# Will this change to a Trainium2 kernel pass its check?

The kernel runs 3 model parts in a row (siglip, confl, internlm) on the 8 cores of one Trainium2 chip. It is written with Tile and Bass and kept as a source tree under src/, which a build step joins into one file. The check builds it, runs it in the instruction-level simulator with the race detector on, and compares the outputs with a reference. The source before the change passes.

## The change

~~~diff
--- a/src/common/attn.py
+++ b/src/common/attn.py
@@ -75,7 +75,8 @@
         (ss, 8): aps(*tensors["qk"]) + banks(e, *SCORES), (tt, 8): aps(P, e.c.ident_b) + banks(e, 2, 3),
         (mx, 8): aps(tensors["small"]) + banks(e, *SCORES), (pp, 8): aps(P, tensors["small"]) + banks(e, *SCORES),
         (ev, 8 - len(by_act)): aps(PT) + banks(e, 2, 3), (ea, len(by_act)): aps(PT) + banks(e, 2, 3),
-        (mo, 4 * len(groups)): aps(tensors["small"], *tensors["send"]) + banks(e, 4, 5, 6, 7),
+        (mo, 4 * len(groups)): aps(*tensors["send"]),
+        (mo, 4 * len(groups) + 1): aps(tensors["small"]) + banks(e, 4, 5, 6, 7),
         **tensors["fill"],
     }
     with e.tc.tile_critical(done=done):
@@ -103,4 +104,6 @@
         empty(7)
         mix(1)
         finish(1)
+        nc.vector.wait_ge(mo, 4 * len(groups))
+        nc.vector.nop().then_inc(mo, 1)
 
--- a/src/common/ffn.py
+++ b/src/common/ffn.py
@@ -36,7 +36,8 @@
         bank = [(0 if i % 2 else 5) + j for j in range(n)]
         done = {
             (pe, n): aps(w, *hid) + banks(e, *bank),
-            (dv, (n + 1) // 2): aps(piece) + banks(e, *bank[0::2]), (ac, n // 2): aps(piece) + banks(e, *bank[1::2]),
+            (dv, (n + 1) // 2): aps(piece), (ac, n // 2): aps(piece),
+            (dv, (n + 1) // 2 + 1): banks(e, *bank[0::2]), (ac, n // 2 + 1): banks(e, *bank[1::2]),
         }
         with e.tc.tile_critical(done=done):
             for j in range(n):
@@ -51,6 +52,9 @@
                     nc.vector.wait_ge(pe, j + 1)
                     nc.vector.tensor_copy(dst, src).then_inc(dv, 1)
                 m += 1
+            for engine, sem, last in ((nc.vector, dv, (n + 1) // 2), (nc.scalar, ac, n // 2)):
+                engine.wait_ge(sem, last)
+                engine.nop().then_inc(sem, 1)
         e.X.claim(f"recv{i}")
         e.X.scatter(recv[i][:], piece[:])
 def total(e, recv, scale, xb, outs, used):
--- a/src/common/norm.py
+++ b/src/common/norm.py
@@ -73,8 +73,8 @@
     mean, var = A.f32(bank[0], W), A.f32(bank[1], W)
     done = {
         (pe, 1): aps(c.ones_b, *used["x"]) + banks(e, bank[0]), (pe, 2): aps(used["sq"], c.ones_b) + banks(e, bank[1], spare),
-        (dv, 1): aps(outs[0]), (dv, 2): aps(outs[1], *used["x"]) + banks(e, bank[0]), (dv, 3): aps(c.rs),
-        (ac, 3): aps(used["sq"], c.eps, c.rs) + banks(e, bank[1]), (ac, 4): aps(c.scrap),
+        (dv, 1): aps(outs[0]), (dv, 2): aps(outs[1]), (dv, 3): aps(c.rs), (dv, 4): aps(*used["x"]) + banks(e, bank[0]),
+        (ac, 3): aps(c.rs), (ac, 4): aps(used["sq"], c.eps, c.scrap) + banks(e, bank[1]),
     }
     with e.tc.tile_critical(done=done):
         for k in range(K):
@@ -94,5 +94,6 @@
         nc.scalar.activation(c.rs[:, 0:W], var, AF.Sqrt, bias=c.eps[:, eps : eps + 1], scale=1.0 / D).then_inc(ac, 1)
         nc.vector.wait_ge(ac, 3)
         nc.vector.reciprocal(c.rs[:, 0:W], c.rs[:, 0:W]).then_inc(dv, 1)
+        nc.vector.nop().then_inc(dv, 1)
         table(e, after).then_inc(ac, 1)
 
--- a/src/common/order.py
+++ b/src/common/order.py
@@ -19,6 +19,9 @@
         return self.n
     def at(self, n=None):
         return (self.sem, self.n if n is None else n)
+    def behind(self, engine):
+        engine.wait_ge(self.sem, self.n)
+        return self(engine.nop())
 def counts(e, *names):
     return [Count(e.sem[n]) for n in names]
 def table(e, func):
--- a/src/common/proj.py
+++ b/src/common/proj.py
@@ -48,10 +48,12 @@
         nc.vector.tensor_tensor(out[:, k0 : k0 + n, :], ps, bias[:, k0 : k0 + n].unsqueeze(2).to_broadcast([128, n, W]), OP.add)
 def back(e, src, K, W, out, bank, used):
     nc, c, A = e.nc, e.c, e.A
-    pe, ac = sems(e, "pe", "ac")
+    pe, dv, ac = sems(e, "pe", "dv", "ac")
     groups = [(k, min(8, K - k)) for k in range(0, K, 8)]
-    cut, n = K * 64, 1 + len(groups)
-    done = {(pe, len(groups)): aps(used["src"], c.ident_b) + banks(e, *bank), (ac, n): aps(used["out"]) + banks(e, *bank)}
+    cut, n = K * 64, len(groups)
+    done = {
+        (pe, len(groups)): aps(used["src"], c.ident_b) + banks(e, *bank), (dv, 1): aps(used["out"]), (ac, n): aps(used["out"]) + banks(e, *bank),
+    }
     with e.tc.tile_critical(done=done):
         for g, (k0, size) in enumerate(groups):
             ps = A.bf(bank[g], size, 128)[0:W]
@@ -61,7 +63,9 @@
             flat, first = ps.rearrange("p k f -> p (k f)"), k0 * 128
             nc.scalar.wait_ge(pe, g + 1)
             if g == 0:
-                nc.scalar.copy(out[0:W, :], flat[:, 0:cut]).then_inc(ac, 1)
+                nc.vector.wait_ge(pe, 1)
+                nc.vector.tensor_copy(out[0:W, :], flat[:, 0:cut]).then_inc(dv, 1)
+                nc.scalar.wait_ge(dv, 1)
             lo = max(first, cut)
             nc.scalar.copy(out[64 : 64 + W, lo - cut : first + size * 128 - cut], flat[:, lo - first :]).then_inc(ac, 1)
 def store(e, out, every, queue="sync"):
--- a/src/confl/last.py
+++ b/src/confl/last.py
@@ -164,11 +164,11 @@
         nc.vector.wait_ge(dv.sem, scaled)
         nc.vector.wait_ge(dv.sem, dv(nc.vector.tensor_tensor(s.cgz[:], s.cgz[:], over(rs, K, N16), OP.mult)))
         dv(nc.vector.tensor_tensor(s.yz[:], s.cgz[:], spread(vec(s, "b_out"), N16), OP.add))
-        done[dv.at()] = aps(s.xz, s.cenz, s.cgz, s.yz, c.rs, s.cols) + banks(e, 3, 4)
+        done[dv.at()] = aps(s.yz)
         done[ac.at()] = aps(s.cenz, s.sqz, c.rs, c.eps) + banks(e, 4)
         piece.empty(dv, ac, (1,))
         done[pe.at()] = aps(s.f2down, *s.hid, s.xmz, s.sqz, c.ident_b, c.ones_b) + banks(e, 0, 1, 2, 3, 4)
-        done[dv.at()] = piece.used()
+        done[dv.at()] = piece.used() + aps(s.xz, s.cenz, s.cgz, c.rs, s.cols) + banks(e, 3, 4)
         done[ac.at()] = piece.used()
     e.X.gather(s.zall[:], s.yz[:].rearrange("p m t -> p (m t)"), hold=True)
     piece.scatter()
--- a/src/internlm/attn.py
+++ b/src/internlm/attn.py
@@ -69,11 +69,11 @@
         nc.scalar.wait_ge(pe.sem, pe(part(64, B)))
         done[pe.at()] = aps(s.pb, s.vb, s.pdiag, s.PT, *s.V, c.ident_b) + banks(e, 0, 3)
         ac(nc.scalar.copy(s.mixT[:], ps.rearrange("p g b -> p (g b)")))
-        done[ac.at()] = aps(s.mixT) + banks(e, 0)
+        done[ac.at()] = aps(s.mixT)
         other.variance()
         other.out(0)
         other.out(1)
         for count, used in other.used().items():
-            done[count.at()] = used
+            done[count.at()] = used + (banks(e, 0) if count is ac else [])
     e.X.gather(s.mall[:], s.mixT[:])
 
--- a/src/schedule.py
+++ b/src/schedule.py
@@ -63,12 +63,13 @@
     cf_proj.window(e)
     cache.turn_keys(e, range(0, 2))
     sg_ffn.turned(e)
+    keep_warm(e, 5, 6)
     arrived(hold=True)
     sg_ffn.send(e)
     cf_proj.project(e)
     e.stream.after(e.cf.mixr)
+    cache.load_keys(e, range(4, 8))
     cf_load.weights_ffn2(e)
-    cache.load_keys(e, range(4, 8))
     sg_ffn.store(e)
     cf_qkv.release(e)
     conv.gate(e)
@@ -96,9 +97,10 @@
     il_qkv.qkv(e)
     il_attn.scores(e, lambda: last.sums(e))
     il_attn.mix(e, last.Norm)
-    il_out.rows(e)
+    keep_warm(e, 6, 6)
     cf_out.turned(e)
     cf_out.send(e)
+    il_out.rows(e)
     il_out.store_rows(e)
     cf_out.store(e)
     il_out.output(e)
--- a/src/siglip/qkv.py
+++ b/src/siglip/qkv.py
@@ -22,35 +22,37 @@
             if k // 2 % 2:
                 nc.scalar.wait_ge(pe.sem, pairs[k // 2])
                 emptied[k] = (ac.sem, ac(nc.scalar.activation(s.hT[:, k, :], src, AF.Identity, bias=b, scale=g)))
-                listed(ac, s.hT[:], *banks(e, k // 2))
+                listed(ac, *banks(e, k // 2))
             else:
                 nc.vector.wait_ge(pe.sem, pairs[k // 2])
                 emptied[k] = (dv.sem, dv(nc.vector.tensor_scalar(s.hT[:, k, :], src, g, b, op0=OP.mult, op1=OP.add)))
-                listed(dv, s.hT[:], *banks(e, k // 2))
-        listed(dv, s.ga[:])
-        listed(ac, *aps(s.ga, s.xn))
+                listed(dv, *banks(e, k // 2))
+        listed(dv, *aps(s.ga, s.hT))
+        listed(ac, *aps(s.ga, s.xn, s.hT), *banks(e, 5))
         nc.vector.wait_ge(pe.sem, rows)
         nc.vector.wait_ge(dv.sem, dv(nc.vector.tensor_copy(s.cols[:, 0:72], A.bf(7, 72))))
         cols = dv(nc.vector.tensor_scalar(s.cols[:, 68:70], s.cols[:, 68:70], SCALE, None, op0=OP.mult))
+        listed(dv, *aps(s.cols), *banks(e, 6))
         def part(bank, j, h, k):
             return nc.tensor.matmul(A.f32(bank, 512)[0:DH], lhsT=s.wqkv[:, j, k, h * DH : (h + 1) * DH], rhs=s.hT[:, k, :], start=k == ORDER[0], stop=k == ORDER[-1])
         for k in ORDER:
             nc.tensor.wait_ge(*emptied[k])
             q0, k0 = part(5, 0, 0, k), part(6, 1, 0, k)
         q0, k0 = pe(q0), pe(k0)
+        listed(pe, *aps(s.wqkv, s.hT, s.xn, s.rows, c.ident_b, c.ones_b), *banks(e, 0, 1, 2, 3, 4, 5, 6))
         nc.tensor.wait_ge(dv.sem, cols)
         for k in ORDER:
             q1 = part(7, 0, 1, k)
         q1 = pe(q1)
-        listed(pe, *aps(s.wqkv, s.hT, s.xn, s.rows, c.ident_b, c.ones_b), *banks(e, 0, 1, 2, 3, 4, 5, 6, 7))
+        listed(pe, *banks(e, 7))
         nc.vector.wait_ge(pe.sem, k0)
         dv(nc.vector.tensor_scalar(s.k0[0:DH, :], A.f32(6, 512)[0:DH], s.cols[0:DH, 70:71], None, op0=OP.add))
-        listed(dv, *aps(s.cols, s.k0), *banks(e, 6, 7))
+        listed(dv, s.k0[:])
         nc.scalar.wait_ge(dv.sem, cols)
         for i, (bank, at) in enumerate(((5, q0), (7, q1))):
             nc.scalar.wait_ge(pe.sem, at)
             out = (s.q0, s.q1)[i]
             ac(nc.scalar.activation(out[0:DH, :], A.f32(bank, 512)[0:DH], AF.Identity, bias=s.cols[0:DH, 68 + i : 69 + i], scale=SCALE))
-            listed(ac, *aps(out), *banks(e, bank))
-        listed(ac, s.cols[:])
+            listed(ac, out[:])
+        listed(ac, *banks(e, 7))
 
~~~

## Review

The change edits src/common/norm.py and adds a count that ends on a nop. Which instructions raise dv and ac, and which of them read the banks, sq, eps and x?

~~~text
$ cat -n src/common/norm.py | sed -n '40,100p'
40	            nc.vector.scalar_tensor_tensor(cen[:, a:b, :], over(mean, b - a, W), -1.0 / D, x[:, a:b, :], op0=OP.mult, op1=OP.add).then_inc(dv, 1)
41	            nc.scalar.wait_ge(dv, i + 1)
42	            nc.scalar.activation(sq[:, a:b, :], cen[:, a:b, :], AF.Square).then_inc(ac, 1)
43	            nc.tensor.wait_ge(ac, i + 1)
44	            for k in range(a, b):
45	                op = nc.tensor.matmul(var, lhsT=c.ones_b[:], rhs=sq[:, k, :], start=k == 0, stop=k == K - 1)
46	        op.then_inc(pe, 1)
47	        if spare is not None:
48	            busy(e, spare, 8).then_inc(pe, 1)
49	        nc.scalar.wait_ge(pe, 2)
50	        nc.scalar.activation(rs, var, AF.Sqrt, bias=c.eps[:, eps : eps + 1], scale=1.0 / D).then_inc(ac, 1)
51	        nc.vector.wait_ge(ac, 3)
52	        nc.vector.reciprocal(rs, rs).then_inc(dv, 1)
53	        n, m = 3, 3
54	        for i, (a, b) in enumerate(half):
55	            nc.vector.wait_ge(dv, 3)
56	            nc.vector.tensor_tensor(cb[:, a:b, :], cen[:, a:b, :], over(rs, b - a, W), OP.mult).then_inc(dv, 1)
57	            n += 1
58	            nc.vector.wait_ge(dv, n)
59	            if not dve_only:
60	                nc.scalar.wait_ge(dv, n)
61	            for k in range(a, b):
62	                o, g, bb = outs[i][:, k - a, :], gain[:, k : k + 1], bias[:, k : k + 1]
63	                if k - a < on_dve[i]:
64	                    nc.vector.tensor_scalar(o, cb[:, k, :], g, bb, op0=OP.mult, op1=OP.add).then_inc(dv, 1)
65	                else:
66	                    nc.scalar.activation(o, cb[:, k, :], AF.Identity, bias=bb, scale=g).then_inc(ac, 1)
67	            n += on_dve[i]
68	        table(e, after).then_inc(ac, 1)
69	def center(e, x, xm, K, W, eps, outs, sq, bank, used, after, spare):
70	    nc, c, A = e.nc, e.c, e.A
71	    pe, dv, ac = sems(e, "pe", "dv", "ac")
72	    D, cut = K * 128, K // 2
73	    mean, var = A.f32(bank[0], W), A.f32(bank[1], W)
74	    done = {
75	        (pe, 1): aps(c.ones_b, *used["x"]) + banks(e, bank[0]), (pe, 2): aps(used["sq"], c.ones_b) + banks(e, bank[1], spare),
76	        (dv, 1): aps(outs[0]), (dv, 2): aps(outs[1], *used["x"]) + banks(e, bank[0]), (dv, 3): aps(c.rs),
77	        (ac, 3): aps(used["sq"], c.eps, c.rs) + banks(e, bank[1]), (ac, 4): aps(c.scrap),
78	    }
79	    with e.tc.tile_critical(done=done):
80	        for k in range(K):
81	            op = nc.tensor.matmul(mean, lhsT=c.ones_b[:], rhs=xm[:, k, :], start=k == 0, stop=k == K - 1)
82	        op.then_inc(pe, 1)
83	        busy(e, spare, 2)
84	        nc.vector.wait_ge(pe, 1)
85	        for i, (a, b) in enumerate(((0, cut), (cut, K))):
86	            nc.vector.scalar_tensor_tensor(outs[i][:], over(mean, b - a, W), -1.0 / D, x[:, a:b, :], op0=OP.mult, op1=OP.add).then_inc(dv, 1)
87	            nc.scalar.wait_ge(dv, i + 1)
88	            nc.scalar.activation(sq[:, a:b, :], outs[i][:], AF.Square).then_inc(ac, 1)
89	            nc.tensor.wait_ge(ac, i + 1)
90	            for k in range(a, b):
91	                op = nc.tensor.matmul(var, lhsT=c.ones_b[:], rhs=sq[:, k, :], start=k == 0, stop=k == K - 1)
92	        op.then_inc(pe, 1)
93	        nc.scalar.wait_ge(pe, 2)
94	        nc.scalar.activation(c.rs[:, 0:W], var, AF.Sqrt, bias=c.eps[:, eps : eps + 1], scale=1.0 / D).then_inc(ac, 1)
95	        nc.vector.wait_ge(ac, 3)
96	        nc.vector.reciprocal(c.rs[:, 0:W], c.rs[:, 0:W]).then_inc(dv, 1)
97	        table(e, after).then_inc(ac, 1)
~~~

The change in src/common/proj.py moves the first copy of back from the scalar engine to the vector engine. Which tiles and banks does the done map of back name, and at which counts?

~~~text
$ cat -n src/common/proj.py | sed -n '1,80p'
1	from concourse import mybir
2	from src.common.order import aps, banks, sems, table
3	OP, AF = mybir.AluOpType, mybir.ActivationFunctionType
4	def project(e, K, W, w, xb, out, copy, bank, used, recv=None, bias=None, src=None):
5	    nc, c, A = e.nc, e.c, e.A
6	    pe, dv, ac = sems(e, "pe", "dv", "ac")
7	    cut = K // 2
8	    groups = [(m, min(4, K - m)) for m in range(0, K, 4)]
9	    n0 = 2 if recv is not None else 0
10	    n, nd = n0 + len(groups), n0 + 2 * len(groups)
11	    done = {
12	        (pe, n): aps(w, *used["src"], *([c.ident_b] if n0 else [])) + banks(e, *bank),
13	        (dv, nd - 1): aps(*used["copy"]), (dv, nd): aps(*(used["src"][1:] if n0 else []), *used["x"], *used["cols"], *used["out"]) + banks(e, *bank),
14	        (ac, 1): aps(c.scrap),
15	    }
16	    with e.tc.tile_critical(done=done):
17	        table(e, AF.Sqrt).then_inc(ac, 1)
18	        if recv is not None:
19	            for i, (a, b) in enumerate(((0, cut), (cut, K))):
20	                ps = A.bf(bank[i], b - a, W)
21	                for k in range(a, b):
22	                    op = nc.tensor.transpose(ps[:, k - a, :], recv[:, k * 128 : (k + 1) * 128], c.ident_b[0:W, 0:W])
23	                op.then_inc(pe, 1)
24	                nc.vector.wait_ge(pe, i + 1)
25	                nc.vector.tensor_tensor(src[:, a:b, :], ps, bias[:, a:b].unsqueeze(2).to_broadcast([128, b - a, W]), OP.add).then_inc(dv, 1)
26	        for half, (a, b) in enumerate(((0, cut), (cut, K))):
27	            if n0:
28	                nc.tensor.wait_ge(dv, half + 1)
29	            for g, (m0, size) in enumerate(groups):
30	                ps = A.f32(bank[n0 + g], size, W)
31	                for j in range(size):
32	                    for k in range(a, b):
33	                        op = nc.tensor.matmul(
34	                            ps[:, j, :], lhsT=w[:, k, (m0 + j) * 128 : (m0 + j + 1) * 128], rhs=src[:, k, :],
35	                            start=j + k == 0, stop=k == K - 1, skip_group_check=True,
36	                        )
37	                if half:
38	                    op.then_inc(pe, 1)
39	                    nc.vector.wait_ge(pe, n0 + g + 1)
40	                    for o in (copy, out):
41	                        nc.vector.tensor_tensor(o[:, m0 : m0 + size, :], ps, xb[:, m0 : m0 + size, :], OP.add).then_inc(dv, 1)
42	def turn(nc, c, A, src, K, W, bias, out, bank):
43	    for k0 in range(0, K, 8):
44	        n = min(8, K - k0)
45	        ps = A.bf(bank + k0 // 8, n, W)
46	        for k in range(n):
47	            nc.tensor.transpose(ps[:, k, :], src[:, (k0 + k) * 128 : (k0 + k + 1) * 128], c.ident_b[0:W, 0:W])
48	        nc.vector.tensor_tensor(out[:, k0 : k0 + n, :], ps, bias[:, k0 : k0 + n].unsqueeze(2).to_broadcast([128, n, W]), OP.add)
49	def back(e, src, K, W, out, bank, used):
50	    nc, c, A = e.nc, e.c, e.A
51	    pe, ac = sems(e, "pe", "ac")
52	    groups = [(k, min(8, K - k)) for k in range(0, K, 8)]
53	    cut, n = K * 64, 1 + len(groups)
54	    done = {(pe, len(groups)): aps(used["src"], c.ident_b) + banks(e, *bank), (ac, n): aps(used["out"]) + banks(e, *bank)}
55	    with e.tc.tile_critical(done=done):
56	        for g, (k0, size) in enumerate(groups):
57	            ps = A.bf(bank[g], size, 128)[0:W]
58	            for k in range(size):
59	                op = nc.tensor.transpose(ps[:, k, :], src[:, k0 + k, :], c.ident_b[:])
60	            op.then_inc(pe, 1)
61	            flat, first = ps.rearrange("p k f -> p (k f)"), k0 * 128
62	            nc.scalar.wait_ge(pe, g + 1)
63	            if g == 0:
64	                nc.scalar.copy(out[0:W, :], flat[:, 0:cut]).then_inc(ac, 1)
65	            lo = max(first, cut)
66	            nc.scalar.copy(out[64 : 64 + W, lo - cut : first + size * 128 - cut], flat[:, lo - first :]).then_inc(ac, 1)
67	def store(e, out, every, queue="sync"):
68	    F = every.shape[2]
69	    def body():
70	        for c in range(2):
71	            getattr(e.nc, queue).dma_start(out=out[:, c * F : (c + 1) * F].rearrange("(r p) f -> p r f", p=64), in_=every[64 * c : 64 * c + 64, :, :])
72	    e.X.on_first(queue, body)
~~~

The pages in docs/ may state the contract of the done map. Where does the documentation describe tile_critical and done?

~~~text
$ grep -rnE 'done=|tile_critical' docs
(library or docs, not printed)
~~~

The grep in docs/ pointed to trainium-docs/programming-models/02-tile.md, lines 118 to 160, where critical sections and done are described. At which instructions does Tile place waits for earlier sections, and what of a tile accessed after its listed count?

~~~text
$ cat -n docs/trainium-docs/programming-models/02-tile.md | sed -n '116,172p'
(library or docs, not printed)
~~~

The docs lines showed that Tile waits by the listed value of each tensor at body instructions and that a listed value must be true. The edit of src/common/ffn.py adds waits and nops behind each piece. What counts do dv and ac reach there, and which instruction reads each bank?

~~~text
$ cat -n src/common/ffn.py | sed -n '1,80p'
1	from concourse import mybir
2	from src.common.order import aps, banks, sems, table
3	OP, AF = mybir.AluOpType, mybir.ActivationFunctionType
4	def tiles(n):
5	    return [(a, min(128, n - a)) for a in range(0, n, 128)]
6	def up(e, halls, rs, K, w, width, bias, func, hid, used):
7	    nc, A = e.nc, e.A
8	    pe, dv, ac = sems(e, "pe", "dv", "ac")
9	    ms, cut = tiles(width), K // 2
10	    done = {
11	        (pe, len(ms)): aps(w, *halls) + banks(e, *range(len(ms))), (dv, len(ms)): aps(rs) + banks(e, *range(len(ms))),
12	        (ac, len(ms)): aps(*used) + banks(e, *range(len(ms))),
13	    }
14	    for m, t in enumerate(hid):
15	        done[(ac, m + 1)] = [*done.get((ac, m + 1), []), t[:]]
16	    with e.tc.tile_critical(done=done):
17	        for i, (a, b) in enumerate(((0, cut), (cut, K))):
18	            for m, (f, n) in enumerate(ms):
19	                ps = A.f32(m, 8, 64)[0:n]
20	                for k in range(a, b):
21	                    rhs = halls[i][:, :, (k - a) * 64 : (k - a + 1) * 64]
22	                    op = nc.tensor.matmul(ps, lhsT=w[:, k, f : f + n], rhs=rhs, start=k == 0, stop=k == K - 1)
23	                if i:
24	                    op.then_inc(pe, 1)
25	                    nc.vector.wait_ge(pe, m + 1)
26	                    nc.vector.tensor_tensor(ps, ps, rs[0:n], OP.mult).then_inc(dv, 1)
27	                    nc.scalar.wait_ge(dv, m + 1)
28	                    nc.scalar.activation(hid[m][0:n, :], A.f32(m, 512)[0:n], func, bias=bias[0:n, m : m + 1]).then_inc(ac, 1)
29	    e.X.grant("hall", *halls, rs)
30	def down(e, hid, width, w, send, recv):
31	    nc, A = e.nc, e.A
32	    pe, dv, ac = sems(e, "pe", "dv", "ac")
33	    ks, m = tiles(width), 0
34	    for i, piece in enumerate(send):
35	        n = piece.shape[2] // 64
36	        bank = [(0 if i % 2 else 5) + j for j in range(n)]
37	        done = {
38	            (pe, n): aps(w, *hid) + banks(e, *bank),
39	            (dv, (n + 1) // 2): aps(piece) + banks(e, *bank[0::2]), (ac, n // 2): aps(piece) + banks(e, *bank[1::2]),
40	        }
41	        with e.tc.tile_critical(done=done):
42	            for j in range(n):
43	                for k, (_, rows) in enumerate(ks):
44	                    op = nc.tensor.matmul(A.f32(bank[j], 512), lhsT=w[0:rows, k, m * 128 : (m + 1) * 128], rhs=hid[k][0:rows, :], start=k == 0, stop=k == len(ks) - 1)
45	                op.then_inc(pe, 1)
46	                dst, src = piece[:, :, j * 64 : (j + 1) * 64], A.f32(bank[j], 8, 64)
47	                if j % 2:
48	                    nc.scalar.wait_ge(pe, j + 1)
49	                    nc.scalar.copy(dst, src).then_inc(ac, 1)
50	                else:
51	                    nc.vector.wait_ge(pe, j + 1)
52	                    nc.vector.tensor_copy(dst, src).then_inc(dv, 1)
53	                m += 1
54	        e.X.claim(f"recv{i}")
55	        e.X.scatter(recv[i][:], piece[:])
56	def total(e, recv, scale, xb, outs, used):
57	    nc, c, A = e.nc, e.c, e.A
58	    pe, dv, ac = sems(e, "pe", "dv", "ac")
59	    bank, n = [3, 4, 0][: len(recv)], len(recv)
60	    done = {(pe, n): aps(c.ident_b, *recv) + banks(e, *bank), (dv, len(outs) * n): aps(*outs[1:], *used) + banks(e, *bank), (ac, 1): aps(c.scrap)}
61	    done.setdefault((dv, len(outs) * (n - 1) + 1), []).extend(aps(outs[0]))
62	    with e.tc.tile_critical(done=done):
63	        table(e, AF.Sqrt).then_inc(ac, 1)
64	        m = 0
65	        for i, piece in enumerate(recv):
66	            size = piece.shape[2] // 64
67	            for r in range(8):
68	                op = nc.tensor.matmul(A.f32(bank[i], size * 64), lhsT=c.ident_b[:], rhs=piece[:, r, :], start=r == 0, stop=r == 7)
69	            op.then_inc(pe, 1)
70	            nc.vector.wait_ge(pe, i + 1)
71	            for o in outs:
72	                nc.vector.scalar_tensor_tensor(o[:, m : m + size, :], A.f32(bank[i], size, 64), scale, xb[:, m : m + size, :], op0=OP.mult, op1=OP.add).then_inc(dv, 1)
73	            m += size
74	def sums(e, recv, bank):
75	    for b, piece in zip(bank, recv):
76	        for r in range(8):
77	            op = e.nc.tensor.matmul(e.A.f32(b, piece.shape[2]), lhsT=e.c.ident_b[:], rhs=piece[:, r, :], start=r == 0, stop=r == 7)
78	    return op, aps(e.c.ident_b, *recv) + banks(e, *bank)
79	def added(e, dv, recv, bank, scale, xb, outs):
80	    at = []
~~~

In src/common/norm.py a bare nop now follows the reciprocal that makes dv 3, and it raises dv with no wait. When does a nop's increment land relative to an earlier, unfinished instruction of the same engine?

~~~text
$ grep -rnE '\bnop\b|nop\(' docs
(library or docs, not printed)
~~~

The docs grep showed memories/02-psum.md lines 210 to 214: a nop is a sequencer instruction, waits only for dispatch of what precedes it, and its increment can come first. The kernel's own tree may already use nops that raise semaphores. Does any stand in src, and what are the callers of center?

~~~text
$ grep -rnE 'nop\(|\.behind\(|center\(|[. ]back\(|load_keys|store_rows|def rows' src
src/schedule.py:22:    cache.load_keys(e, range(8, 16))
src/schedule.py:39:    cache.load_keys(e, range(0, 4))
src/schedule.py:71:    cache.load_keys(e, range(4, 8))
src/schedule.py:102:    il_out.store_rows(e)
src/internlm/attn.py:68:        other.center()
src/internlm/cache.py:3:def load_keys(e, chunks):
src/internlm/load.py:3:def rows(e):
src/internlm/out.py:4:def rows(e):
src/internlm/out.py:14:def store_rows(e):
src/common/proj.py:49:def back(e, src, K, W, out, bank, used):
src/common/norm.py:69:def center(e, x, xm, K, W, eps, outs, sq, bank, used, after, spare):
src/common/stream.py:15:    def rows(self, rows, parts):
src/common/stream.py:23:        sync.keepalive_nop([sync.lower_ap(tile[:])])
src/confl/last.py:198:    def center(self):
src/confl/ffn.py:15:    norm.center(e, x, xm, K, W, 1, s.h, s.sq[:, :, 0:W], [1, 2], {"x": src, "sq": s.sq}, AF.Silu, 5)
src/confl/load.py:7:def rows(e):
src/confl/qkv.py:21:    norm.center(e, s.xf, s.xm, K, W, 1, s.h, s.sq[:, :, 0:W], [1, 2], {"x": [s.xf, s.xm], "sq": s.sq}, AF.Exp, 5)
src/confl/out.py:5:    proj.back(e, s.yT, K, W, s.yn, [5], {"src": s.yT, "out": s.yn})
src/siglip/proj.py:12:    norm.center(e, s.x1, s.xm, K, W, 0, s.h, s.sq, [6, 7], {"x": [s.x1, s.xm], "sq": s.sq}, AF.Gelu_apprx_tanh, 5)
src/siglip/ffn.py:23:    proj.back(e, s.yT, K, W, s.yn, [5, 6], {"src": s.yT, "out": s.yn})
~~~

norm.py line 96 writes c.rs behind the wait for ac 3, and c.rs is listed at (dv, 3) and at (ac, 3). The earlier grep named src/siglip/proj.py line 12 as a caller of norm.center. Which instruction uses c.rs next?

~~~text
$ cat -n src/siglip/proj.py | sed -n '1,30p'
1	from concourse import mybir
2	from src.common import norm, proj
3	from src.siglip.config import K, W
4	OP, AF = mybir.AluOpType, mybir.ActivationFunctionType
5	def residual_in(e):
6	    proj.turn(e.nc, e.c, e.A, e.sg.xo[:], K, W, e.sg.cols[:, 18:27], e.sg.xb, 5)
7	def project(e):
8	    nc, s = e.nc, e.sg
9	    recv = s.mixr[:].rearrange("p r f -> p (r f)")
10	    used = {"src": [s.mixr, s.mixT], "x": [s.xb], "cols": [s.cols], "out": [s.x1], "copy": [s.xm]}
11	    proj.project(e, K, W, s.wo, s.xb, s.x1, s.xm, [0, 1, 2, 3, 4], used, recv=recv, bias=s.cols[:, 54:63], src=s.mixT)
12	    norm.center(e, s.x1, s.xm, K, W, 0, s.h, s.sq, [6, 7], {"x": [s.x1, s.xm], "sq": s.sq}, AF.Gelu_apprx_tanh, 5)
13	    e.X.centred(s.hall, s.rall, s.h, e.c.rs[:, 0:W])()
14	    nc.gpsimd.tensor_tensor(s.xb[:], s.x1[:], norm.spread(s.cols[:, 45:54], W), OP.add)
~~~

The check runs with its race detector on. How does the detector judge a wait that increments of unordered instructions can meet?

~~~text
$ grep -rnE '[Rr]ace detector|semaphore race|[Ss]emaphoreRace|sem.*race' docs
(library or docs, not printed)
~~~

The docs lines show that a nop waits only for dispatch. src/siglip/proj.py line 13 passes c.rs to X.centred right behind norm.center. How is rs sent, and what would Tile make it wait for?

~~~text
$ cat -n src/common/exchange.py | sed -n '1,75p'
1	from concourse import mybir
2	from concourse.replica_groups import get_cc_xor_peer_info
3	ENGINES_TO_FIRST = 4 * 16 + 4 * 8
4	class Exchange:
5	    def __init__(self, tc, cc):
6	        self.tc, self.cc, self.used, self.credits = tc, cc, 0, {}
7	    def _sem(self):
8	        self.used += 1
9	        return self.cc.sems[self.used - 1]
10	    def gather(self, every, mine, hold=False):
11	        self.sent(every, mine)(hold)
12	    def sent(self, every, mine):
13	        sem = self._sem()
14	        inc = self.cc.remote_dma_broadcast_einops(every, mine, remote_sem=sem, repeat="R p f -> S p R f")
15	        return lambda hold=False: self.cc.wait_inc(sem, inc, acquire=[every], block_collective=hold)
16	    def scatter(self, recv, send):
17	        self.scattered(recv, send)()
18	    def scattered(self, recv, send):
19	        sem = self._sem()
20	        inc = self.cc.remote_dma_broadcast_einops(
21	            recv.rearrange("p r f -> p (r f)"), send.rearrange("p s f -> p (s f)"), remote_sem=sem, rearrange="R p (S f) -> S p (R f)", sizes={"S": 8}
22	        )
23	        return lambda hold=False: self.cc.wait_inc(sem, inc, acquire=[recv], block_collective=hold)
24	    def to_first(self, every, mine):
25	        sem = self._sem()
26	        for arm in self.tc.SwitchCoreId([mybir.EngineType.Pool], n=128):
27	            r = arm.logical % 8
28	            to = get_cc_xor_peer_info(arm.logical, r, node_id_4=arm.node_id_4)
29	            self.cc.remote_dma(
30	                every[:, r, :], mine, remote_sem=sem, pid=to.peer_pid, routing_id=to.peer_routing_id, dma_engine_mask=to.peer_dma_mask
31	            )
32	            if r == 0:
33	                self.cc.wait_inc(sem, ENGINES_TO_FIRST, acquire=[every])
34	    def on_first(self, queue, body):
35	        engines = {"sync": [mybir.EngineType.SP], "scalar": [mybir.EngineType.Activation, mybir.EngineType.SP]}[queue]
36	        for arm in self.tc.SwitchCoreId(engines, n=128):
37	            if arm.logical % 8 == 0:
38	                body()
39	    def grant(self, name, *buffers):
40	        sem = self._sem()
41	        signal = self.cc.remote_sem_update_broadcast(sem, release=[b[:] for b in buffers])
42	        self.credits[name] = (sem, signal.ins.remote_sem_inc())
43	    def grant_pieces(self, recv):
44	        for i, piece in enumerate(recv):
45	            self.grant(f"recv{i}", piece)
46	    def claim(self, name):
47	        if name in self.credits:
48	            self.cc.wait_inc(*self.credits.pop(name), block_collective=True)
49	    def centred(self, halls, rall, h, rs):
50	        self.claim("hall")
51	        for every, mine in zip(halls, h):
52	            self.gather(every[:], mine[:].rearrange("p k t -> p (k t)"))
53	        return self.sent(rall[:], rs)
~~~

The deciding point is what a wait may assume of a nop. The nop grep named lines of docs memories/02-psum.md. What does the page say of a wait or drain in front of it?

~~~text
$ cat -n docs/trainium-docs/memories/02-psum.md | sed -n '206,218p'
(library or docs, not printed)
~~~

The lines showed that c.rs is sent behind (dv, 3) and that docs call a trailing nop no completion signal. Does the check stop on the nop in src/common/norm.py?

## Verdict

1. The change moves release counts, adds counter nops, moves a copy in proj.back to the vector engine and reorders src/schedule.py.
2. common/attn.py and ffn.py: the nops follow a wait for the previous count.
3. proj.back: the scalar engine waits for dv 1, so ac still covers the bank.
4. common/norm.py weighs most. Before, the reciprocal of c.rs (line 96) was the third and last dv increment, and (dv, 3) released c.rs. Now a bare nop follows with no wait for the reciprocal.
5. The memories/02-psum.md page says that a nop waits only for dispatch, so its increment can be the third while the reciprocal still runs. Tile still takes dv 3 as the end of c.rs.
6. X.centred sends c.rs next (siglip/proj.py line 13). Its wait likely asks for dv 3, which either increment can meet: a semaphore race.

Forecast: semaphore race.

## The check

~~~text
tile_stack_siglip_confl_internlm.py: 37 modules, 1969 lines
E   concourse.bass_interp.WorkerRaceCondition: Worker process crashed during simulation: 1 (exit code 1), 2 (exit code 1), 3 (exit code 1), 4 (exit code 1), 5 (exit code 1), 6 (exit code 1), 7 (exit code 1), 8 (exit code 1)
E   Worker 1 raised bass_rust.SemaphoreRace: Pool (I-1176) waits for semaphore $106 dv >= 56, which can be met by DVE (I-1161) (incremented it to 56) and also by DVE (I-1162) (incremented it to 57): on hardware the wait may pass after either.
E   (The other workers' errors are in this exception's `raised`, and on stderr.)
1 failed
~~~

## Finding the cause

The run named Pool (I-1176) waiting for dv 56, which DVE (I-1161) and DVE (I-1162) can both meet, so the answer held. This patch puts a wait for the reciprocal's count in front of the nop. Is that enough for a pass?

Two DVE increments in a row, the second to 57, match the end of norm.center in src/common/norm.py: the reciprocal of c.rs, third in the section, and behind it the added nop, fourth. The instruction numbers were not traced to lines, so this match is likely. A nop waits only for dispatch of the reciprocal, so its increment can come as the third while c.rs is still being written. (dv, 3) lists c.rs, and X.centred sends c.rs next, likely the Pool wait named. The line of the change that set it off is nc.vector.nop().then_inc(dv, 1), which has no wait in front of it.

~~~diff
--- a/src/common/norm.py
+++ b/src/common/norm.py
@@ -94,6 +94,7 @@
         nc.scalar.activation(c.rs[:, 0:W], var, AF.Sqrt, bias=c.eps[:, eps : eps + 1], scale=1.0 / D).then_inc(ac, 1)
         nc.vector.wait_ge(ac, 3)
         nc.vector.reciprocal(c.rs[:, 0:W], c.rs[:, 0:W]).then_inc(dv, 1)
+        nc.vector.wait_ge(dv, 3)
         nc.vector.nop().then_inc(dv, 1)
         table(e, after).then_inc(ac, 1)
 
~~~

The wait makes the nop follow the finished reciprocal, so dv 3 can be met by the reciprocal and dv 4 by the nop. The semaphore race should go away and the check likely passes. The reordered schedule is the part least examined and could still show another fault.

~~~text
tile_stack_siglip_confl_internlm.py: 37 modules, 1970 lines
Relative error of output 0 in the simulator: 3.684e-03
Relative error of output 1 in the simulator: 5.353e-03
Relative error of output 2 in the simulator: 6.357e-03
1 passed
~~~

## Why

In norm.center of src/common/norm.py, the reciprocal that writes c.rs makes the section's third increment of dv, and the done map lists c.rs at (dv, 3). The change added nc.vector.nop().then_inc(dv, 1) behind it with no wait between. The first run raised SemaphoreRace: a Pool wait for dv 56 could be met by DVE (I-1161) or by DVE (I-1162). The message names no source line, but adding nc.vector.wait_ge(dv, 3) before that nop was the one edit, and the next run passed. That isolates the missing wait; that the Pool wait belongs to the sending of c.rs by X.centred remains likely.

In these runs, a listed dv value failed when an unordered nop behind the listed instruction could also supply it, and held with no such nop or with a wait before it.

Read before the verdict: src/common/norm.py:40-100, src/common/proj.py:1-80, docs/trainium-docs/programming-models/02-tile.md:116-172, src/common/ffn.py:1-80, src/siglip/proj.py:1-30, src/common/exchange.py:1-75, docs/trainium-docs/memories/02-psum.md:206-218.
